# Will this change to a Trainium2 kernel pass its check?

The kernel runs 4 model parts in a row (lintf, samvit, mingru, tinystar) on the 8 cores of one Trainium2 chip. It is written with Tile and Bass and kept as a source tree under src/, which a build step joins into one file. The check builds it, runs it in the instruction-level simulator with the race detector on, and compares the outputs with a reference. The source before the change passes.

## The change

~~~diff
--- a/src/common/exchange.py
+++ b/src/common/exchange.py
@@ -1,17 +1,6 @@
-from concourse.libnrt import PhysicalAddress, get_dma_mask_from_physical, logical_to_physical_core_id
+from src.common.routes import ARMS, increments, rank_of, transfers
 from src.common.types import CORES, POOL, SP
 GROUP = [list(range(CORES))]
-ARMS = 256
-def rank_of(arm):
-    return arm.logical % CORES
-def route(arm, rank):
-    phys = logical_to_physical_core_id(arm.logical - rank_of(arm) + rank, arm.node_id_4, trn_type="TRN2")
-    pa = PhysicalAddress.from_phys(phys)
-    return dict(pid=pa.pnc, routing_id=pa.rid, dma_engine_mask=get_dma_mask_from_physical(arm.pa.phys, phys))
-def engines_to(arm, rank, sender):
-    base = arm.logical - rank_of(arm)
-    a, b = (logical_to_physical_core_id(base + r, arm.node_id_4, trn_type="TRN2") for r in (sender, rank))
-    return bin(get_dma_mask_from_physical(a, b)).count("1")
 class Exchange:
     def __init__(self, env, cc):
         self.env, self.cc, self.slots, self.pending = env, cc, list(cc.sems), {}
@@ -23,52 +12,44 @@
         inc = self.cc.remote_dma_broadcast_einops(dst, src, remote_sem=sem, repeat=pattern)
         self.cc.wait_inc(sem, inc, acquire=[dst])
         return self.cc.last_trigger
-    def gather_from(self, senders, dst_of, src, dst):
-        sem, last = self.slots.pop(0), None
-        for arm in self.env.tc.SwitchCoreId([POOL], n=ARMS):
-            me = rank_of(arm)
-            for r in range(CORES) if me in senders else ():
-                self.cc.remote_dma(dst_of(me), src, remote_sem=sem, **route(arm, (me + r) % CORES))
-            self.cc.wait_inc(sem, sum(engines_to(arm, me, r) for r in senders), acquire=[dst])
     def scatter_all(self, dst, src, pattern):
         sem = self.slots.pop(0)
         inc = self.cc.remote_dma_broadcast_einops(dst, src, remote_sem=sem, rearrange=pattern)
         self.cc.wait_inc(sem, inc, acquire=[dst])
         return self.cc.last_trigger
-    def swap(self, pairs):
+    def point_to_point(self, pieces_of, targets_of, acquire):
         sem = self.slots.pop(0)
         for arm in self.env.tc.SwitchCoreId([POOL], n=ARMS):
-            to = route(arm, rank_of(arm) ^ 1)
-            for dst, src in pairs:
-                self.cc.remote_dma(dst, src, remote_sem=sem, **to)
-        self.cc.wait_inc(sem, 16 * len(pairs), acquire=[dst for dst, _ in pairs])
+            me = rank_of(arm)
+            if pieces := list(pieces_of(me)):
+                self.cc.remote_dma_fused(transfers(arm, sem.sem, pieces))
+            if acquire and (n := increments(arm, me, targets_of)):
+                self.cc.wait_inc(sem, n, acquire=acquire)
+        return sem
+    def gather_from(self, senders, dst_of, src, dst):
+        targets = lambda r: range(CORES) if r in senders else ()
+        self.point_to_point(lambda r: [(t, dst_of(r), src) for t in targets(r)], targets, [dst])
+    def swap(self, dst, src):
+        self.point_to_point(lambda r: [(r ^ 1, dst, src)], lambda r: [r ^ 1], [dst])
+    def hand_rows(self, dst, src, first_of, rows, parts):
+        def cuts(sender):
+            for owner in range(CORES):
+                for first, n, at in parts:
+                    lo = max(first + n * owner, first_of(sender))
+                    hi = min(first + n * (owner + 1), first_of(sender) + rows)
+                    if lo < hi:
+                        yield owner, lo - first_of(sender), at + lo - first - n * owner, hi - lo
+        def pieces(sender):
+            return [(owner, dst[b : b + n, :], src[a : a + n, :]) for owner, a, b, n in cuts(sender)]
+        self.point_to_point(pieces, lambda r: [cut[0] for cut in cuts(r)], [dst[:]])
     def to_root(self, key, pieces):
-        sem = self.slots.pop(0)
-        for arm in self.env.tc.SwitchCoreId([POOL], n=ARMS):
-            for dst_of, src in pieces:
-                self.cc.remote_dma(dst_of(rank_of(arm)), src, remote_sem=sem, **route(arm, 0))
-        self.pending[key] = (sem, len(pieces))
+        targets = lambda r: [0] * len(pieces)
+        sem = self.point_to_point(lambda r: [(0, dst_of(r), src) for dst_of, src in pieces], targets, ())
+        self.pending[key] = (sem, targets)
     def at_root(self, key, rows, out):
-        sem, n = self.pending.pop(key)
+        sem, targets = self.pending.pop(key)
         for arm in self.env.tc.SwitchCoreId([POOL, SP], n=ARMS):
             if rank_of(arm) == 0:
-                self.cc.wait_inc(sem, n * sum(engines_to(arm, 0, r) for r in range(CORES)), acquire=[rows])
+                self.cc.wait_inc(sem, increments(arm, 0, targets), acquire=[rows])
                 self.env.nc.sync.dma_start(out=out, in_=rows)
-    def hand_rows(self, dst, src, first_of, rows, parts):
-        sem = self.slots.pop(0)
-        def pieces(sender, owner):
-            for first, n, at in parts:
-                lo = max(first + n * owner, first_of(sender))
-                hi = min(first + n * (owner + 1), first_of(sender) + rows)
-                if lo < hi:
-                    yield lo - first_of(sender), at + lo - first - n * owner, hi - lo
-        for arm in self.env.tc.SwitchCoreId([POOL], n=ARMS):
-            me = rank_of(arm)
-            for owner in range(CORES):
-                for a, b, n in pieces(me, owner):
-                    self.cc.remote_dma(
-                        dst[b : b + n, :], src[a : a + n, :], remote_sem=sem, **route(arm, owner)
-                    )
-            got = sum(engines_to(arm, me, r) for r in range(CORES) for _ in pieces(r, me))
-            self.cc.wait_inc(sem, got, acquire=[dst[:]])
 
--- /dev/null
+++ b/src/common/routes.py
@@ -0,0 +1,38 @@
+from concourse.kernels.custom_comms.operand import DstId, remote_transfer
+from concourse.libnrt import PhysicalAddress, get_dma_mask_from_physical, logical_to_physical_core_id
+from src.common.types import CORES
+ARMS = 256
+ENGINES = 16
+def rank_of(arm):
+    return arm.logical % CORES
+def physical(arm, rank):
+    return logical_to_physical_core_id(arm.logical - rank_of(arm) + rank, arm.node_id_4, trn_type="TRN2")
+def share_engines(arm, sender, targets):
+    masks = [get_dma_mask_from_physical(physical(arm, sender), physical(arm, t)) for t in targets]
+    narrow = [i for i, m in enumerate(masks) if m.bit_count() < ENGINES]
+    wide = [i for i in range(len(masks)) if i not in narrow]
+    free, out = (1 << ENGINES) - 1, [0] * len(masks)
+    for group, other in ((narrow, wide), (wide, ())):
+        for n, i in enumerate(group):
+            mine = [e for e in range(ENGINES) if (masks[i] & free) >> e & 1]
+            spare = len(mine) // (len(group) - n) if group is wide or not other else ENGINES // len(masks)
+            out[i] = sum(1 << e for e in mine[:spare])
+            free &= ~out[i]
+    assert all(out), (sender, targets, out)
+    return out
+def transfers(arm, sem, pieces):
+    masks = share_engines(arm, rank_of(arm), [target for target, _, _ in pieces])
+    out = []
+    for mask, (target, dst, src) in zip(masks, pieces):
+        pa = PhysicalAddress.from_phys(physical(arm, target))
+        to = [DstId(rid=pa.rid, pnc=pa.pnc)]
+        out.append(remote_transfer(dst_ids=to, dma_engine_mask=mask, remote_sem=sem, src=src, dst=dst))
+    return out
+def increments(arm, receiver, targets_of):
+    total = 0
+    for sender in range(CORES):
+        targets = list(targets_of(sender))
+        masks = share_engines(arm, sender, targets) if targets else ()
+        total += sum(m.bit_count() for m, t in zip(masks, targets) if t == receiver)
+    return total
+
--- a/src/lintf/mlp.py
+++ b/src/lintf/mlp.py
@@ -23,13 +23,14 @@
     def down(j):
         steps = [(hid[:, j * c.CHUNK + i, :], plan.down[j][:, i, :]) for i in range(c.CHUNK)]
         contract(env, plan.ps_y[:], steps, opened=True, last=j == len(plan.down) - 1)
-    for part in plan.x1:
-        add_rows(env, plan.ps_y[:], part[:])
     for j, ps in enumerate(plan.ps_up):
         columns_of(env, ps, plan.up, lambda k: plan.hm[:, k, :], first=j * c.CHUNK)
         nc.scalar.activation(out=hid[:, j * c.CHUNK : (j + 1) * c.CHUNK, :], in_=ps[:], func=ACT.Gelu_apprx_tanh)
         if j:
             down(j - 1)
+        else:
+            for part in plan.x1:
+                add_rows(env, plan.ps_y[:], part[:])
     down(len(plan.ps_up) - 1)
 def round_out(env, plan):
     env.nc.scalar.copy(out=env.y0[:], in_=plan.ps_y[:])
--- a/src/samvit/mlp.py
+++ b/src/samvit/mlp.py
@@ -14,7 +14,7 @@
     for i, (ps, (a, z)) in enumerate(zip(sums, c.WIDE)):
         contract(env, ps[:], steps_of(a, z), opened=True)
         last = (env.nc.vector.tensor_copy if i else env.nc.scalar.copy)(out=sent[OTHER, a:z], in_=ps[OTHER, :])
-    env.ex.swap([(plan.got[:], sent[OTHER, :])])
+    env.ex.swap(plan.got[:], sent[OTHER, :])
     return last
 def open_projection(env, plan):
     plan.ps_o = open_pair_sums(env, plan, c.BANKS["o"], "b_o")
@@ -30,7 +30,7 @@
     xn = layer_norm(env, plan.t, "m", parts, c.EPS, c.D)
     plan.hm = env.shared["sv_hm"]
     last = normed_columns(env, c.BANKS["turn_m"], xn, lambda k: plan.hm[:, 0, k, :], plan.vec, "g_m", "b_m", c.KT)
-    env.ex.swap([(plan.hm[:, 1, :, :], plan.hm[:, 0, :, :])])
+    env.ex.swap(plan.hm[:, 1, :, :], plan.hm[:, 0, :, :])
     for first, ps in parts:
         plan.x1 = split_rows(env, plan.t, "x1", ps, first, c.D)
     return last
--- a/src/samvit/qkv.py
+++ b/src/samvit/qkv.py
@@ -18,7 +18,7 @@
     last = normed_columns(
         env, c.BANKS["turn_a"], xn, lambda k: plan.h[:, 0, k, :], plan.vec, "g_a", "b_a", 4, again=((4, 0), (5, 1))
     )
-    env.ex.swap([(plan.h[:, 1, :, :], plan.h[:, 0, :, :])])
+    env.ex.swap(plan.h[:, 1, :, :], plan.h[:, 0, :, :])
     return last
 def heads_columns(env, plan, ps, weight):
     columns_of(env, ps, weight, lambda k: both(plan.h, k), halves=2)
--- a/src/schedule.py
+++ b/src/schedule.py
@@ -83,7 +83,7 @@
     sent = lf_state.share(env, a)
     stream.run(a.up_loads(env) + a.down_loads(env), after=sent)
     b.load_bias(env)
-    stream.run(b.vec.loads + b.attention_loads(env))
+    stream.run(b.vec.loads + b.attention_loads(env) + b.up_loads(env))
     env.const.later(env)
     lf_qkv.queries(env, a)
     lf_mix.open_bank(env, a)
@@ -102,7 +102,7 @@
     b.vec.turn(sv.BANKS["vec"])
     last = sv_qkv.normed(env, b, a.ps_y[0 : sv.ROWS, :])
     lf_mlp.round_out(env, a)
-    stream.run(b.up_loads(env) + (down := b.down_loads(env))[:4], after=last)
+    stream.run(b.down_loads(env) + g.loads(env) + d.cache_loads(env, "k_past"), after=last)
     load_table(env, ACT.Exp)
     lf_out.send_out(env, a)
     sv_qkv.open_banks(env, b)
@@ -114,35 +114,33 @@
     sv_mlp.open_projection(env, b)
     sv_attn.mix(env, b)
     last = sv_mlp.project(env, b)
-    stream.run(down[4:], after=last)
+    mlp = g.mlp_loads(env)
+    stream.run(mlp[:1], after=last)
     load_table(env, ACT.Gelu_apprx_tanh)
     last = sv_mlp.share_normed(env, b)
-    stream.run(g.loads(env) + d.cache_loads(env, "k_past"), after=last)
+    stream.run(d.vec.loads + mlp[1:], after=last)
     sv_mlp.open_banks(env, b)
-    warm(env, 3, 8)
+    ts_cache.turn_keys(env, d, (0, 1))
     last = sv_mlp.mlp(env, b)
-    mlp = g.mlp_loads(env)
-    stream.run(d.vec.loads + mlp[:1], after=last)
+    d.place_weights(env)
+    stream.run(d.loads(env, ("w_q", "w_k", "w_v")), after=last)
+    ts_cache.turn_keys(env, d, (2, 3))
     sv_mlp.finish(env, b)
-    mingru(env, b, g, d, mlp)
-def mingru(env, b, g, d, mlp):
+    mingru(env, b, g, d)
+def mingru(env, b, g, d):
     stream = env.stream
     g.vec.turn(mg.BANKS["vec"])
     g.vec.widen()
     last = mg_gates.share_rows(env, g, b.ps_y[0][0 : mg.BLOCK, :])
     sv_mlp.round_out(env, b)
-    stream.run(mlp[1:3], after=last)
+    stream.run(d.cache_loads(env, "v_past") + d.loads(env, ("w_o", "w_up", "w_down")), after=last)
     mg_gates.hand_rows(env, g)
     sv_mlp.send_out(env, b)
-    warm(env, 2, 10)
+    ts_cache.turn_keys(env, d, (4, 5))
     mg_gates.gates(env, g)
-    sent = mg_gates.recur(env, g)
-    d.place_weights(env)
-    stream.run(mlp[3:], after=sent)
-    stream.run(d.loads(env, ("w_q", "w_k", "w_v")) + d.cache_loads(env, "v_past") + d.loads(env, ("w_o", "w_up", "w_down")))
+    mg_gates.recur(env, g)
     d.vec.turn(ts.BANKS["vec"])
     d.vec.widen()
-    ts_cache.turn_keys(env, d, range(ts.DUOS))
     mg_mlp.open_projection(env, g)
     mg_mlp.project(env, g)
     warm(env, 0, 8)
--- a/src/tinystar/config.py
+++ b/src/tinystar/config.py
@@ -20,7 +20,7 @@
     rows=("b_k", "b_v", "b_q", "b_o", "b_up", "b_down"), runs=(("g_a", 1), ("b_a", 1), ("g_m", 1), ("b_m", 1)), twice=("b_k",)
 )
 BANKS = dict(
-    vec=3, cache=(3, 7), turn_a=(2, 7), q=(3, 4), new=5, turn_q=6, s=(0, 2), pt=(4, 5), mix=7, o=(0, 1), turn_m=(2, 7),
+    vec=3, cache=(7, 3), turn_a=(2, 7), q=(3, 4), new=5, turn_q=6, s=(0, 2), pt=(4, 5), mix=7, o=(0, 1), turn_m=(2, 7),
     up=3, part=(4, 5), y=(6, 0),
 )
 
~~~

## Review

The diff replaces the exchange helpers, moves loads and key turns earlier, and reverses the cache banks of tinystar. What does the second part of src/schedule.py, where the moved loads and the moved key turns stand, order before the change?

~~~text
$ cat -n src/schedule.py | sed -n '81,160p'
81	    lf_qkv.keys_values(env, a)
82	    lf_state.part(env, a)
83	    sent = lf_state.share(env, a)
84	    stream.run(a.up_loads(env) + a.down_loads(env), after=sent)
85	    b.load_bias(env)
86	    stream.run(b.vec.loads + b.attention_loads(env))
87	    env.const.later(env)
88	    lf_qkv.queries(env, a)
89	    lf_mix.open_bank(env, a)
90	    warm(env, 6, 12)
91	    lf_state.total(env, a)
92	    lf_mix.mix(env, a)
93	    lf_mix.project(env, a)
94	    load_table(env, ACT.Gelu_apprx_tanh)
95	    a.vec.widen()
96	    warm(env, 6, 8)
97	    lf_mlp.normed(env, a)
98	    lf_mlp.mlp(env, a)
99	def samvit(env, a, b, d):
100	    stream, g = env.stream, Mingru(env)
101	    g.vec.clear()
102	    b.vec.turn(sv.BANKS["vec"])
103	    last = sv_qkv.normed(env, b, a.ps_y[0 : sv.ROWS, :])
104	    lf_mlp.round_out(env, a)
105	    stream.run(b.up_loads(env) + (down := b.down_loads(env))[:4], after=last)
106	    load_table(env, ACT.Exp)
107	    lf_out.send_out(env, a)
108	    sv_qkv.open_banks(env, b)
109	    sv_attn.open_scores(env, b)
110	    warm(env, 3, 6)
111	    sv_qkv.heads(env, b)
112	    sv_attn.scores(env, b)
113	    sv_attn.weights(env, b)
114	    sv_mlp.open_projection(env, b)
115	    sv_attn.mix(env, b)
116	    last = sv_mlp.project(env, b)
117	    stream.run(down[4:], after=last)
118	    load_table(env, ACT.Gelu_apprx_tanh)
119	    last = sv_mlp.share_normed(env, b)
120	    stream.run(g.loads(env) + d.cache_loads(env, "k_past"), after=last)
121	    sv_mlp.open_banks(env, b)
122	    warm(env, 3, 8)
123	    last = sv_mlp.mlp(env, b)
124	    mlp = g.mlp_loads(env)
125	    stream.run(d.vec.loads + mlp[:1], after=last)
126	    sv_mlp.finish(env, b)
127	    mingru(env, b, g, d, mlp)
128	def mingru(env, b, g, d, mlp):
129	    stream = env.stream
130	    g.vec.turn(mg.BANKS["vec"])
131	    g.vec.widen()
132	    last = mg_gates.share_rows(env, g, b.ps_y[0][0 : mg.BLOCK, :])
133	    sv_mlp.round_out(env, b)
134	    stream.run(mlp[1:3], after=last)
135	    mg_gates.hand_rows(env, g)
136	    sv_mlp.send_out(env, b)
137	    warm(env, 2, 10)
138	    mg_gates.gates(env, g)
139	    sent = mg_gates.recur(env, g)
140	    d.place_weights(env)
141	    stream.run(mlp[3:], after=sent)
142	    stream.run(d.loads(env, ("w_q", "w_k", "w_v")) + d.cache_loads(env, "v_past") + d.loads(env, ("w_o", "w_up", "w_down")))
143	    d.vec.turn(ts.BANKS["vec"])
144	    d.vec.widen()
145	    ts_cache.turn_keys(env, d, range(ts.DUOS))
146	    mg_mlp.open_projection(env, g)
147	    mg_mlp.project(env, g)
148	    warm(env, 0, 8)
149	    mg_mlp.mlp(env, g)
150	    tinystar(env, g, d)
151	def tinystar(env, g, d):
152	    ts_qkv.normed(env, d, g.ps_y[0 : ts.ROWS, :])
153	    mg_mlp.round_out(env, g)
154	    load_table(env, ACT.Exp)
155	    mg_mlp.send_out(env, g)
156	    ts_qkv.open_banks(env, d)
157	    ts_qkv.queries(env, d)
158	    ts_qkv.new_entries(env, d)
159	    ts_cache.order_values(env, d)
160	    ts_attn.scores(env, d)
~~~

Lines 99 to 149 put the key turns after recur, the down loads of samvit in two parts, and the loads of g and d later than the changed order does. What does stream.run do with its loads and with after, and on which queues?

~~~text
$ cat -n src/common/stream.py | sed -n '1,40p'
1	from src.common.arena import KB, bytes_of
2	from src.common.order import follow
3	SMALL = 48 * KB
4	RUN = 1536
5	class Stream:
6	    def __init__(self, env, ring):
7	        self.env, self.n, self.sections = env, 0, 0
8	        self.ring = [env.tc.alloc_semaphore(f"stream{i}") for i in range(ring)]
9	    def run(self, loads, after=None):
10	        nc, tc = self.env.nc, self.env.tc
11	        done, counts, small, together = {}, [0] * len(self.ring), 0, []
12	        vectors = tc.alloc_semaphore(f"vectors{self.sections}")
13	        self.sections += 1
14	        with tc.tile_critical(done=done) as section:
15	            for tile, dst, src in loads:
16	                if dst.shape[0] * bytes_of(dst.shape, dst.dtype) < SMALL:
17	                    nc.sync.dma_start(out=dst, in_=src).then_inc(vectors, 16)
18	                    small += 16
19	                    together.append(tile)
20	                    continue
21	                slot = self.n % len(self.ring)
22	                if counts[slot]:
23	                    nc.sync.wait_ge(self.ring[slot], counts[slot])
24	                nc.sync.dma_start(out=dst, in_=src, max_dma_last_dim=RUN).then_inc(self.ring[slot], 16)
25	                counts[slot] += 16
26	                done.setdefault((self.ring[slot], counts[slot]), []).append(tile)
27	                self.n += 1
28	            if small:
29	                done[(vectors, small)] = together
30	        if after is not None:
31	            follow(self.env, section, after)
32	def by_rows(weight):
33	    return weight.rearrange("(k p) n -> p k n", p=128)
34	def by_runs(weight):
35	    return weight.rearrange("(p k) n -> p k n", p=128)
36	def pieces(tile, src, count=1):
37	    kt = tile.shape[1]
38	    step = -(-kt // count)
39	    parts = [slice(k, min(k + step, kt)) for k in range(0, kt, step)]
40	    return [(tile[:], tile[:, k, :], src[:, k, :]) for k in parts]
~~~

Where does the plan of tinystar place its cache and weights, and what does place_weights take?

~~~text
$ cat -n src/tinystar/plan.py | sed -n '1,44p'
1	from src.common.stream import by_rows, by_runs, pieces
2	from src.common.types import P, whole
3	from src.common.vectors import Vectors
4	from src.tinystar import config as c
5	class Plan:
6	    def __init__(self, env):
7	        cache = env.arena.tenant("cache", "ts")
8	        self.t = env.arena.tenant("work", "ts")
9	        self.vec = Vectors(env, c.PREFIX, **c.VECTORS)
10	        self.main, self.rest = {}, {}
11	        for name in ("k_past", "v_past"):
12	            self.main[name] = cache.tile(name, [P, c.ROWS, c.MAIN, c.E])
13	            self.rest[name] = cache.tile(name + "_rest", [c.REST + 1, c.ROWS, c.E])
14	        self.kt = cache.tile("kt", [P, c.DUOS, c.KEYS])
15	    def place_weights(self, env):
16	        tile = env.arena.tenant("weights_b", "ts").tile
17	        self.weights = {"w_k": tile("w_k", [P, c.KT, 2, c.E]), "w_v": tile("w_v", [P, c.KT, c.E])}
18	        for name, shape in (
19	            ("w_q", [P, c.KT, c.D]), ("w_o", [P, c.KT, c.D]), ("w_up", [P, c.KT, c.HID]), ("w_down", [P, c.HT, c.D]),
20	        ):
21	            self.weights[name] = tile(name, shape)
22	    def cache_loads(self, env, name):
23	        out, tile, rest = [], self.main[name], self.rest[name]
24	        src = whole(env.ins[c.PREFIX + name]).rearrange("b o s e -> (b o) s e")
25	        main = src[:, 0 : c.MAIN * P, :].rearrange("b (p j) e -> p b j e", j=c.MAIN)
26	        for b in (0, c.DUOS):
27	            out.append((tile[:], tile[:, b : b + c.DUOS, :, :], main[:, b : b + c.DUOS, :, :]))
28	        out.append((rest[:], rest[0 : c.REST, :, :], src[:, c.MAIN * P : c.PAST, :].rearrange("b p e -> p b e")))
29	        return out
30	    def loads(self, env, names):
31	        out = []
32	        for name in names:
33	            tile = self.weights[name]
34	            by = by_rows if name in ("w_o", "w_down") else by_runs
35	            src = by(whole(env.ins[c.PREFIX + name]))
36	            if name == "w_k":
37	                out += [(tile[:], tile[:, :, half, :], src) for half in (0, 1)]
38	            else:
39	                out += pieces(tile, src, 1 if name == "w_v" else 2)
40	        return out
41	    def values(self, j, duo):
42	        two = slice(2 * duo, 2 * duo + 2)
43	        v = self.v[:, j, two, :] if j < c.MAIN else self.rest["v_past"][:, two, :]
44	        return v.rearrange("p b e -> p (b e)")
~~~

Which banks and which tiles does turn_keys take for a list of duos, and does it rely on being called once?

~~~text
$ cat -n src/tinystar/cache.py | sed -n '1,16p'
1	from src.common.types import BF16, P
2	from src.tinystar import config as c
3	def turn_keys(env, plan, duos):
4	    nc, ident = env.nc, env.const.ident
5	    for duo in duos:
6	        ps = env.arena.bank(c.BANKS["cache"][duo % 2], [P, c.PAST], BF16)
7	        for j in range(c.MAIN):
8	            for b in (0, 1):
9	                half = slice(b * c.E, (b + 1) * c.E)
10	                nc.tensor.transpose(ps[half, j * P : (j + 1) * P], plan.main["k_past"][:, 2 * duo + b, j, :], ident[:])
11	        rest = plan.rest["k_past"][0 : c.REST, 2 * duo : 2 * duo + 2, :].rearrange("p b e -> p (b e)")
12	        nc.tensor.transpose(ps[:, c.MAIN * P : c.PAST], rest, ident[0 : c.REST, 0 : c.REST])
13	        (nc.vector.tensor_copy if duo % 2 else nc.scalar.copy)(out=plan.kt[:, duo, 0 : c.PAST], in_=ps[:])
14	def order_values(env, plan):
15	    plan.v = env.arena.tenant("cache", "ts_v").tile("v", [P, c.MAIN, c.ROWS, c.E])
16	    env.nc.vector.tensor_copy(out=plan.v[:].rearrange("p j b e -> p b j e"), in_=plan.main["v_past"][:])
~~~

Which tiles does the plan of samvit place, and which of its regions can now meet loads that come earlier?

~~~text
$ cat -n src/samvit/plan.py | sed -n '1,41p'
1	import concourse.bass as bass
2	from src.common.stream import by_rows, pieces
3	from src.common.types import P, SP, whole
4	from src.common.vectors import Vectors
5	from src.samvit import config as c
6	class Plan:
7	    def __init__(self, env):
8	        self.w = env.arena.tenant("weights_b", "sv")
9	        self.t = env.arena.tenant("work", "sv")
10	        self.vec = Vectors(env, c.PREFIX, **c.VECTORS)
11	        own = [P, c.KT, c.HEADS * c.E]
12	        self.weights = {name: self.w.tile(name, own) for name in ("w_k", "w_v", "w_q")}
13	        self.weights["w_o"] = self.w.tile("w_o", [P, c.PAIRS, c.D])
14	        self.up = self.w.tile("up", [P, c.KT, c.HID])
15	        self.down = [self.w.tile(f"down{j}", [P, c.CHUNK, c.D]) for j in range(c.CHUNKS)]
16	        self.bias = env.shared["sv_bias"]
17	    def attention_loads(self, env):
18	        out = []
19	        for name, tile in self.weights.items():
20	            out += pieces(tile, by_rows(whole(env.ins[c.PREFIX + name])), 2)
21	        return out
22	    def up_loads(self, env):
23	        return pieces(self.up, by_rows(whole(env.ins[c.PREFIX + "w_up"])), 6)
24	    def down_loads(self, env):
25	        down, out = by_rows(whole(env.ins[c.PREFIX + "w_down"])), []
26	        for j, tile in enumerate(self.down):
27	            out += pieces(tile, down[:, j * c.CHUNK : (j + 1) * c.CHUNK, :], 2)
28	        return out
29	    def load_bias(self, env):
30	        flat = whole(env.ins[c.PREFIX + "pos_bias"])
31	        def load(a, b, shift):
32	            src = bass.AP(
33	                tensor=flat.tensor, offset=c.BIAS_MID - (c.ROWS - 1) + (b - a) * shift,
34	                ap=[[1, c.ROWS], [c.BIAS_LEN, c.HEADS], [1, c.ROWS]],
35	            )
36	            env.nc.sync.dma_start(out=self.bias[a * c.ROWS : (a + 1) * c.ROWS, :, b, :], in_=src)
37	        for a in (0, 1):
38	            load(a, a, 0)
39	        for rank in env.ex.arms([SP]):
40	            for a in (0, 1):
41	                load(a, 1 - a, -c.ROWS if rank % 2 else c.ROWS)
~~~

Weights_b holds samvit tiles until tinystar takes it, cache holds k_past and v_past, and Stream.run restarts its counts in each section. Hazards so far: banks 7 and 3 in turn_keys against samvit and mingru banks, weights_b overlap, ring counts, engine masks and counts of the fused transfers. Which banks and sizes does the samvit config set for the stages in which turn_keys is now placed?

~~~text
$ cat -n src/samvit/config.py | sed -n '1,22p'
1	from src.common.types import PAIR
2	PREFIX = "samvit_"
3	POSITIONS, ROWS, WINDOW = 512, 64, 128
4	SRC, D, KT = 512, 768, 6
5	HEADS, E = 6, 64
6	PAIRS = HEADS // 2
7	HALF = HEADS // 2
8	SCALE = 0.125
9	HID, HT, CHUNK, CHUNKS = 1536, 12, 4, 3
10	EPS = 1e-6
11	BIAS_MID, BIAS_LEN = 511, 1023
12	STATS, REPEAT = ((0, 0, 256), (0, 256, 512)), 0
13	WIDE = ((0, 512), (512, 768))
14	SHARDS = {
15	    **{PREFIX + name: (None, PAIR) for name in ("w_k", "w_v", "w_q", "w_up")},
16	    **{PREFIX + name: (PAIR,) for name in ("b_k", "b_v", "b_q", "b_up")},
17	    **{PREFIX + name: (PAIR, None) for name in ("pos_bias", "w_o", "w_down")},
18	}
19	VECTORS = dict(rows=("g_a", "b_a", "b_k", "b_v", "b_q", "b_o", "g_m", "b_m", "b_up", "b_down"))
20	BANKS = dict(
21	    vec=0, turn_a=(0, 7), k=1, v=2, q=4, s=(5, 6), pt=(7, 0), mix=1, o=(2, 3), turn_m=(7, 0), up=(4, 5, 6), y=(1, 0),
22	)
~~~

In samvit's mlp, which tiles does the stage read and write, and what does it return as last, on which the loads of w_q, w_k and w_v are now made to follow?

~~~text
$ cat -n src/samvit/mlp.py | sed -n '1,64p'
1	from src.common.mm import add_rows, columns_of, contract, split_rows
2	from src.common.norms import layer_norm
3	from src.common.turn import normed_columns
4	from src.common.types import ACT, P
5	from src.samvit import config as c
6	OWN, OTHER = slice(0, c.ROWS), slice(c.ROWS, 2 * c.ROWS)
7	def open_pair_sums(env, plan, banks, bias):
8	    out = [env.arena.bank(bank, [P, z - a]) for bank, (a, z) in zip(banks, c.WIDE)]
9	    for ps, (a, _) in zip(out, c.WIDE):
10	        plan.vec.open_rows(ps[:], bias, a, half=True)
11	    return out
12	def send_sums(env, plan, sums, name, steps_of):
13	    sent, plan.got = plan.t.tile("sent_" + name, [P, c.D]), env.shared["sv_" + name]
14	    for i, (ps, (a, z)) in enumerate(zip(sums, c.WIDE)):
15	        contract(env, ps[:], steps_of(a, z), opened=True)
16	        last = (env.nc.vector.tensor_copy if i else env.nc.scalar.copy)(out=sent[OTHER, a:z], in_=ps[OTHER, :])
17	    env.ex.swap([(plan.got[:], sent[OTHER, :])])
18	    return last
19	def open_projection(env, plan):
20	    plan.ps_o = open_pair_sums(env, plan, c.BANKS["o"], "b_o")
21	    for ps, (a, z) in zip(plan.ps_o, c.WIDE):
22	        add_rows(env, ps[OWN, :], env.y0[OWN, a % c.SRC : a % c.SRC + z - a])
23	def project(env, plan):
24	    w = plan.weights["w_o"]
25	    return send_sums(env, plan, plan.ps_o, "o", lambda a, z: [(plan.mixed[:, k, :], w[:, k, a:z]) for k in range(c.PAIRS)])
26	def share_normed(env, plan):
27	    for ps, (a, z) in zip(plan.ps_o, c.WIDE):
28	        add_rows(env, ps[OWN, :], plan.got[:, a:z], late=True)
29	    parts = [(a, ps[OWN, :]) for ps, (a, _) in zip(plan.ps_o, c.WIDE)]
30	    xn = layer_norm(env, plan.t, "m", parts, c.EPS, c.D)
31	    plan.hm = env.shared["sv_hm"]
32	    last = normed_columns(env, c.BANKS["turn_m"], xn, lambda k: plan.hm[:, 0, k, :], plan.vec, "g_m", "b_m", c.KT)
33	    env.ex.swap([(plan.hm[:, 1, :, :], plan.hm[:, 0, :, :])])
34	    for first, ps in parts:
35	        plan.x1 = split_rows(env, plan.t, "x1", ps, first, c.D)
36	    return last
37	def open_banks(env, plan):
38	    plan.ps_up = [env.arena.bank(bank, [P, c.CHUNK, P]) for bank in c.BANKS["up"]]
39	    for j, ps in enumerate(plan.ps_up):
40	        plan.vec.open_columns(ps[:], "b_up", j * c.CHUNK)
41	    plan.ps_y = open_pair_sums(env, plan, c.BANKS["y"], "b_down")
42	def mlp(env, plan):
43	    nc, t = env.nc, plan.t
44	    hid = t.tile("hid", [P, c.HT, P])
45	    for j, ps in enumerate(plan.ps_up):
46	        columns_of(env, ps, plan.up, lambda k: plan.hm[:, :, k, :], first=j * c.CHUNK, halves=2)
47	        nc.scalar.activation(out=hid[:, j * c.CHUNK : (j + 1) * c.CHUNK, :], in_=ps[:], func=ACT.Gelu_apprx_tanh)
48	    def steps(a, z):
49	        return [(hid[:, m, :], plan.down[m // c.CHUNK][:, m % c.CHUNK, a:z]) for m in range(c.HT)]
50	    for ps, (a, z) in zip(plan.ps_y, c.WIDE):
51	        for part in plan.x1:
52	            add_rows(env, ps[OWN, :], part[:, a:z])
53	    return send_sums(env, plan, plan.ps_y, "y", steps)
54	def finish(env, plan):
55	    for ps, (a, z) in zip(plan.ps_y, c.WIDE):
56	        add_rows(env, ps[OWN, :], plan.got[:, a:z], late=True)
57	def round_out(env, plan):
58	    for ps, (a, z) in zip(plan.ps_y, c.WIDE):
59	        env.nc.vector.tensor_copy(out=env.y1[:, a:z], in_=ps[OWN, :])
60	def send_out(env, plan):
61	    rows = env.shared["sv_out"]
62	    env.ex.to_root("sv", [(lambda r: rows[r * c.ROWS : (r + 1) * c.ROWS, :], env.y1[:])])
63	def store(env):
64	    env.ex.at_root("sv", env.shared["sv_out"][:, :], env.outs[1][:, :])
~~~

Samvit holds banks 4, 5, 6, 1 and 0 from open_banks on, and finish keeps banks 1 and 0. Which banks do mingru's gates and recurrence hold while keys 4 and 5 are turned before gates?

~~~text
$ cat -n src/mingru/gates.py | sed -n '1,56p'
1	from src.common.act import twice_silu
2	from src.common.mm import contract
3	from src.common.norms import rms_norm
4	from src.common.turn import normed_columns
5	from src.common.types import ACT, ALU, F32, P
6	from src.mingru import config as c
7	def share_rows(env, plan, x):
8	    xn = rms_norm(env, plan.t, "a", x, c.EPS)
9	    own = plan.t.tile("h_own", [P, c.KT, c.BLOCK])
10	    normed_columns(env, c.BANKS["turn_a"], xn, lambda k: own[:, k, :], plan.vec, "g_a", None, c.KT, runs=True)
11	    plan.h = env.shared["mg_h"]
12	    sent = env.ex.gather_from(
13	        range(c.BLOCKS), lambda r: plan.h[:, r, :], own[:].rearrange("p k t -> p (k t)"), plan.h[:]
14	    )
15	    return sent
16	def hand_rows(env, plan):
17	    plan.x = env.shared["mg_x"]
18	    env.ex.hand_rows(plan.x, env.y1[:, 0 : c.D], lambda r: r * c.BLOCK if r < c.BLOCKS else c.ROWS, c.BLOCK, c.PARTS)
19	def gates(env, plan):
20	    nc, t = env.nc, plan.t
21	    half = t.tile("half", [P, 1], F32)
22	    nc.vector.tensor_scalar(
23	        out=half[:], in0=plan.vec.col("b_f"), scalar1=c.SHIFT, scalar2=0.5, op0=ALU.add, op1=ALU.mult
24	    )
25	    ps = {}
26	    for name in ("f", "u", "y"):
27	        ps[name] = env.arena.bank(c.BANKS[name], [P, c.ROWS])
28	        steps = [
29	            (plan.weights["w_" + name][:, k, :], plan.h[:, 0 : c.BLOCKS, k * c.BLOCK : (k + 1) * c.BLOCK])
30	            for k in range(c.KT)
31	        ]
32	        contract(env, ps[name][:].rearrange("p (b t) -> p b t", b=c.BLOCKS), steps)
33	    row = [P, c.ROWS]
34	    turn, plan.keep, lose, plan.feed = (t.tile(name, row, F32) for name in ("turn", "keep", "lose", "feed"))
35	    nc.scalar.activation(out=turn[:], in_=ps["f"][:], func=ACT.Tanh, bias=half[:], scale=0.5)
36	    nc.vector.tensor_scalar(out=lose[:], in0=turn[:], scalar1=-0.5, scalar2=0.5, op0=ALU.mult, op1=ALU.add)
37	    nc.vector.tensor_scalar(out=plan.keep[:], in0=turn[:], scalar1=0.5, scalar2=0.5, op0=ALU.mult, op1=ALU.add)
38	    nc.vector.scalar_tensor_tensor(
39	        out=plan.feed[:], in0=ps["u"][:], scalar=plan.vec.col("b_u"), in1=lose[:], op0=ALU.add, op1=ALU.mult
40	    )
41	    plan.side = t.tile("side", row, F32)
42	    plan.trail = t.tile("trail", row, F32)
43	    nc.vector.tensor_tensor_scan(
44	        out=plan.trail[:], data0=plan.keep[:], data1=plan.feed[:], initial=0.0, op0=ALU.mult, op1=ALU.add
45	    )
46	    twice_silu(env, plan.side[:], ps["y"][:], t.tile("gate", row, F32)[:])
47	def recur(env, plan):
48	    slots = env.shared["mg_slots"]
49	    for first, n, at in c.PARTS:
50	        rows = slice(first, first + 8 * n)
51	        env.nc.vector.scalar_tensor_tensor(
52	            out=slots[:, :, at : at + n], in0=plan.trail[:, rows].rearrange("p (s n) -> p s n", n=n), scalar=0.5,
53	            in1=plan.side[:, rows].rearrange("p (s n) -> p s n", n=n), op0=ALU.mult, op1=ALU.mult,
54	        )
55	    plan.g = env.shared["mg_g"]
56	    return env.ex.scatter_all(plan.g[:], slots[:], "R p S f -> S p R f")
~~~

Which banks, parts and sizes does the config of mingru set?

~~~text
$ grep -rnE . src/mingru/config.py
1:from src.common.types import ALL
2:PREFIX = "mingru_"
3:ROWS, BLOCK, BLOCKS = 320, 64, 5
4:D, KT = 512, 4
5:CHANNELS = 1024
6:NEXT, REST, FIRST_NEXT = 12, 28, 224
7:REST_AT, SLOT = 32, 60
8:PARTS = ((FIRST_NEXT, NEXT, 0), (0, REST, REST_AT))
9:HID, HT, GROUP = 1536, 12, 6
10:EPS, SHIFT = 1e-6, 1.5
11:SHARDS = {
12:    PREFIX + "w_y": (None, ALL), PREFIX + "w_u": (None, ALL), PREFIX + "w_f": (None, ALL),
13:    PREFIX + "b_u": (ALL,), PREFIX + "b_f": (ALL,),
14:}
15:VECTORS = dict(rows=("b_u", "b_f", "b_o"), runs=(("g_a", 1), ("g_m", 1)))
16:BANKS = dict(vec=3, turn_a=(3, 7), f=4, u=5, y=6, o=7, turn_m=(2, 3), gate=(4, 0), up=(5, 1), down=6)
~~~

Banks 7 and 3 are free of samvit sums after share_normed (banks 1, 0, 4, 5, 6) and of mingru f, u, y (4, 5, 6). Open: fused transfer rules and the section semaphores. What do the docs say about done, semaphore reuse across critical sections, and fused transfers with engine masks?

~~~text
$ grep -rnE 'done=|`done`|remote_dma_fused|fused|dma_engine_mask|engine mask' docs
(library or docs, not printed)
~~~

The docs search pointed to docs/trainium-docs/programming-models/02-tile.md lines 118 to 160: sections with done count from their entry and may share a semaphore. Under what rules does a later section wait before it reuses one?

~~~text
$ cat -n docs/trainium-docs/programming-models/02-tile.md | sed -n '132,168p'
(library or docs, not printed)
~~~

Lines 153 to 157 of 02-tile.md show that, in a section with done=, an instruction of the body is held until previous work on its own tensors is done, and that a semaphore listed in done= is counted until the context closes, with its count at entry added to the body's own wait_ge. Engine masks stay open.

## Verdict

1. The change fuses the point-to-point sends with shared engine masks (the broadcasts of gather_all and scatter_all stay), loads weights earlier, turns keys 0 to 5 during samvit and mingru, and adds lintf x1 after the first up block.
2. Banks: turn_keys takes 7 and 3. Samvit then holds 4, 5, 6, 1, 0 (samvit/config.py line 21); its bank 3 is last read by split_rows in share_normed. Mingru gates take 4, 5, 6. Closed.
3. Memory: samvit and tinystar share weights_b; w_q, w_k and w_v follow the last copy in sv_mlp.mlp, which reads the sums of the down product. Closed.
4. Ring: by 02-tile.md line 157 Tile raises each wait_ge of the body on a listed semaphore by the value counted when the section is entered, so new section sizes do not clash. k_past is issued before turn_keys needs it. Closed.
5. Counts: increments repeats share_engines with the sender's own target order, for gather_from, hand_rows and to_root, one slot per exchange. Sender 4 has six pieces in hand_rows (owners 2 to 7), receivers sum the same masks. Closed for the count.
6. Lintf: x1 is added before down(0), which runs at j = 1, and the stop flag comes in the last down. Closed.
7. Open: the pair masks of the fabric were not read, so the assert in share_engines and the engine split of fused sends weigh most. They likely hold, so the kernel likely passes.

Forecast: passes.

## The check

~~~text
tile_stack_lintf_samvit_mingru_tinystar.py: 39 modules, 1482 lines
Relative error of output 0 in the simulator: 2.725e-03
Relative error of output 1 in the simulator: 3.810e-03
Relative error of output 2 in the simulator: 4.899e-03
Relative error of output 3 in the simulator: 5.425e-03
1 passed
~~~

## What the pass rests on

The changed kernel passed with relative errors from 2.725e-03 to 5.425e-03, which does not say whether the pair masks are wide. The engine split was left open. Does the run stop once increments counts the full pair masks while transfers still sends on shared ones?

The safety of the fused sends rests on increments adding up the same share_engines masks that transfers sends with. Each transfer of a fused send, built here with the exchange semaphore as its destination's semaphore, raises it once for each engine in that transfer's mask. In gather_from each of five senders has eight targets, so the disjoint shares are smaller than the pair masks. With full pair masks counted, the receivers would expect more increments than arrive, and the accesses to the mg_h buffer should wait for ever in the run. The swaps, with one target each, should still count right.

~~~diff
--- a/src/common/routes.py
+++ b/src/common/routes.py
@@ -32,7 +32,7 @@
     total = 0
     for sender in range(CORES):
         targets = list(targets_of(sender))
-        masks = share_engines(arm, sender, targets) if targets else ()
+        masks = [get_dma_mask_from_physical(physical(arm, sender), physical(arm, t)) for t in targets]
         total += sum(m.bit_count() for m, t in zip(masks, targets) if t == receiver)
     return total
 
~~~

The run should deadlock, not the build: workers should be reported waiting for a semaphore of the exchange, first at the mingru gather_from, with fewer increments present than the wait asks for. No race should be reported.

~~~text
tile_stack_lintf_samvit_mingru_tinystar.py: 39 modules, 1482 lines
E   concourse.bass_interp.DeadlockException: Deadlock detected!
Core 1 deadlocked waiting for Sem139 (Activation_88), sem=50 is_ge 66 in I-6117
Core 1 deadlocked waiting for Sem108 (collective_7_88), sem=8 is_ge 32 in I-8382:  PL EventSemaphore wait:S[collective_7_88]>=32  update:S[collective_7_88]+=24 layer=timed_kernel
Core 1 deadlocked waiting for Sem107 (collective_6_88), sem=10 is_ge 72 in I-5564
Core 1 deadlocked waiting for Sem139 (Activation_88), sem=50 is_ge 51 in I-5583
Core 1 deadlocked waiting for Sem138 (PE_88), sem=480 is_ge 484 in I-5582
(cores stuck: [0, 1, 2, 3, 4, 5, 6, 7]; every core's waits and its program are in check.log)
1 failed
~~~

## Why

In src/common/routes.py, increments and transfers take their masks from the same share_engines, so the count a receiver waits for on the exchange semaphore matches what the fused sends add. The run that made increments count full pair masks, while transfers kept the shared ones, bears this out: it deadlocked, with core 1 at 10 of 72 on collective_6 and 8 of 32 on collective_7. The 10 fits gather_from in src/mingru/gates.py: five senders, each giving two engines to a target. The runs do not isolate the earlier loads, the moved key turns, the swapped cache banks or the later x1 rows in src/lintf/mlp.py.

In these runs the kernel passed where receivers counted the engines that the sends to them used, and deadlocked where they counted more than the sends used.

Read before the verdict: src/schedule.py:81-160, src/common/stream.py:1-40, src/tinystar/plan.py:1-44, src/tinystar/cache.py:1-16, src/samvit/plan.py:1-41, src/samvit/config.py:1-22, src/samvit/mlp.py:1-64, src/mingru/gates.py:1-56, docs/trainium-docs/programming-models/02-tile.md:132-168.
